# Will this change to a Trainium2 kernel pass its check?

The kernel runs 3 model parts in a row (jina, sd15, granite350) on the 8 cores of one Trainium2 chip. It is written with Tile and Bass and kept as a source tree under src/, which a build step joins into one file. The check builds it, runs it in the instruction-level simulator with the race detector on, and compares the outputs with a reference. The source before the change passes.

## The change

~~~diff
--- a/src/common/stream.py
+++ b/src/common/stream.py
@@ -1,3 +1,7 @@
+def blocks(tensor, dst, src, width=256):
+    n = dst.shape[-1]
+    cut = lambda ap, a: ap[:, a : min(n, a + width)] if len(ap.shape) == 2 else ap[:, :, a : min(n, a + width)]
+    return [(tensor, cut(dst, a), cut(src, a)) for a in range(0, n, width)]
 class Stream:
     def __init__(self, k):
         self.k = k
--- a/src/granite/load.py
+++ b/src/granite/load.py
@@ -1,3 +1,4 @@
+from src.common.stream import blocks
 from src.granite.config import PAIRS
 TILED = "(t p) c -> p t c"
 STEP = PAIRS // 4
@@ -13,5 +14,5 @@
 def weights(k, names, after):
     t = k.granite
     tensors = {"q": t.wq, "k": t.wk, "v": t.wv, "o": t.wo, "gate": t.w_gate, "up": t.w_up, "down": t.w_down}
-    k.stream.load("g_load_w", [_weight(k, tensors[x], x) for x in names], after=after)
+    k.stream.load("g_load_w", [load for x in names for load in blocks(*_weight(k, tensors[x], x))], after=after)
 
--- a/src/jina/attend.py
+++ b/src/jina/attend.py
@@ -50,20 +50,15 @@
         s.dve(k.dve.tensor_scalar(out=diag[:], in0=k.const.eye[:], scalar1=t.inv[b][:], scalar2=None, op0=ALU.mult))
 def turn(k, u):
     t, b, b4, b5, pt, diag = k.jina, u.b, k.ps.b4, k.ps.b5, k.jina.pt[u.d], k.jina.diag[u.d]
-    with Section(k, "j_turn", pt, b4) as s:
+    with Section(k, "j_turn", pt) as s:
         at = lambda j: slice(128 * j, 128 * j + 128)
-        for j in range(4):
-            last = mm.turn(k, b4[:, at(j)], t.p[b][:, at(j)], diag[:])
-        n = s.pe(last)
-        k.act.wait_ge(s.PE, n)
-        s.act(k.act.copy(out=pt[:, 0:512], in_=b4[:]))
-        for j in range(2):
-            last = mm.turn(k, b5[:, at(j)], t.p[b][:, at(4 + j)], diag[:])
-        s.out(s.PE, s.pe(last), t.p[b], diag, b5)
-def leave(k, u):
-    pt, b5 = k.jina.pt[u.d], k.ps.b5
-    with Section(k, "j_leave", pt, b5) as s:
-        s.dve(k.dve.tensor_copy(out=pt[:, 512:768], in_=b5[:, 0:256]))
+        for bank, first, count in ((b4, 0, 4), (b5, 4, 2)):
+            for j in range(count):
+                last = mm.turn(k, bank[:, at(j)], t.p[b][:, at(first + j)], diag[:])
+            n = s.pe(last)
+            k.act.wait_ge(s.PE, n)
+            s.out(s.ACT, s.act(k.act.copy(out=pt[:, 128 * first : 128 * (first + count)], in_=bank[:, 0 : 128 * count])), bank)
+        s.out(s.PE, n, t.p[b], diag)
 def mix(k, u):
     t, p, pt, half = k.jina, u.p, k.jina.pt[u.d], u.p.part.half
     bank = k.ps.b6 if u.c == 2 else k.ps.b7
@@ -77,11 +72,7 @@
         blocks = 128 // half
         dst = p.mix[:, blocks * u.i : blocks * (u.i + 1), :]
         split = lambda ap: ap.rearrange("p (s i) -> p s i", i=half)
-        if u.c == 1:
-            k.act.wait_ge(s.PE, n)
-            s.act(k.act.activation(out=dst[:, :, 0:half], in_=split(bank[:, 0:128]), func=ACT.Identity, bias=vectors.column(k, "jina_b_v", 0, 128)))
-        else:
-            k.dve.wait_ge(s.PE, n)
-            bias = vectors.column(k, "jina_b_v", 1, 64)
-            s.dve(k.dve.tensor_scalar(out=dst[0:64, :, half : 2 * half], in0=split(out), scalar1=bias, scalar2=None, op0=ALU.add))
+        k.act.wait_ge(s.PE, n)
+        part, src, rows = (dst[:, :, 0:half], bank[:, 0:128], 128) if u.c == 1 else (dst[0:64, :, half : 2 * half], out, 64)
+        s.act(k.act.activation(out=part, in_=split(src), func=ACT.Identity, bias=vectors.column(k, "jina_b_v", u.c - 1, rows)))
 
--- a/src/jina/load.py
+++ b/src/jina/load.py
@@ -1,4 +1,5 @@
 from concourse import bass
+from src.common.stream import blocks
 TILED = "(t p) c -> p t c"
 def _weight(k, w, x):
     return w, w[:], k.ins[f"jina_w_{x}"][:, :].rearrange(TILED, p=128)
@@ -22,7 +23,8 @@
             loads.append((t.xo, t.xo[at : at + p.half, :], rows[bass.ds(k.pid, 1), parity][0]))
             at += p.half
     wo = ins["jina_w_o"][:, :].rearrange("(g r) f -> r g f", r=192)
-    loads += [(t.wo_ab, t.wo_ab[:], wo[0:128]), (t.wo_c, t.wo_c[0:64], wo[128:192])]
-    loads += [_weight(k, w, x) for w, x in ((t.w_gate, "gate"), (t.w_up, "up"), (t.w_down, "down"))]
+    loads += blocks(t.wo_ab, t.wo_ab[:], wo[0:128]) + blocks(t.wo_c, t.wo_c[0:64], wo[128:192])
+    for w, x in ((t.w_gate, "gate"), (t.w_up, "up"), (t.w_down, "down")):
+        loads += blocks(*_weight(k, w, x))
     k.stream.load("j_load_own", loads)
 
--- a/src/jina/qkv.py
+++ b/src/jina/qkv.py
@@ -24,9 +24,13 @@
         for f in range(6):
             last = mm.turn(k, bank[:, 128 * f : 128 * f + 128], t.x[i][:, 128 * f : 128 * f + 128], k.const.eye[:])
         n = s.pe(last)
-        k.dve.wait_ge(s.PE, n)
-        src = bank[:, 0:768].rearrange("p (f r) -> p f r", f=6)
-        free.append((s.DVE, s.dve(k.dve.tensor_copy(out=t.x_t[:, :, 128 * i : 128 * i + 128], in_=src))))
+        dst, src = t.x_t[:, :, 128 * i : 128 * i + 128], bank[:, 0:768].rearrange("p (f r) -> p f r", f=6)
+        if i % 2:
+            k.act.wait_ge(s.PE, n)
+            free.append((s.ACT, s.act(k.act.copy(out=dst, in_=src))))
+        else:
+            k.dve.wait_ge(s.PE, n)
+            free.append((s.DVE, s.dve(k.dve.tensor_copy(out=dst, in_=src))))
 def _features(k, ps, w, lo, hi, n):
     t = k.jina
     for a in range(0, n, 512):
--- a/src/schedule.py
+++ b/src/schedule.py
@@ -88,8 +88,6 @@
             j_attend.scores(k, u[n + 1], pair[(n + 1) % 2])
         if n < 9:
             j_attend.weigh(k, u[n], pair[n % 2])
-        if n >= 2:
-            j_attend.leave(k, u[n - 2])
         if 1 <= n < 10:
             j_attend.invert(k, u[n - 1])
             j_attend.turn(k, u[n - 1])
@@ -109,8 +107,8 @@
     exchange.scatter(k, rest.mix_in[:], rest.mix[:], "side")
     ffn.table(k, ffn.TANH)
     j_mixer.add_bias(k, crit)
-    s_memory.make(k)
-    warm(k, ps.P0, 5)
+    _keys(k, 6, (ps.P0, 0), (ps.b4, 0), (ps.b5, 0))
+    warm(k, ps.P0, 3)
     there = token.new(k)
     banks = (ps.b7[:], 0), (ps.P1[:, 0:512], 0), (ps.P1[:, 512:1024], 1)
     ffn.whole(k, j_mixer.net(k, crit), (ps.P1, ps.b6, ps.b7), banks, there)
@@ -118,9 +116,8 @@
     g_load.past_keys(k, 1, None)
     ffn.table(k, ffn.LOGS)
     exchange.scatter(k, crit.sums[:], crit.all[:])
+    s_memory.make(k)
     exchange.gather(k, k.sd15.cross[:], k.sd15.pack[:], "side")
-    j_mixer.project(k, rest)
-    norm.center(k, j_mixer.job(k, rest, "a"))
     vectors.make(k, 1, ps.b4)
     j_mixer.total(k, crit)
     g_load.weights(k, "q", token.drop(k))
@@ -132,14 +129,13 @@
     drip = lambda n: lambda: _drip(k, n)
     _norm(k, s_own.first_job(k, crit.y_t), lambda: warm(k, ps.P1, 3, 512), lambda: None)
     exchange.gather(k, every, t.h[:].rearrange(FLAT))
-    norm.finish(k, j_mixer.job(k, rest, "a"))
+    j_mixer.project(k, rest)
+    norm.layer(k, j_mixer.job(k, rest, "a"))
     exchange.gather(k, rest.all[:], rest.x1_b[:].rearrange(FLAT), "side")
     s_own.residual(k, crit.y_t)
-    rows_out.turn(k, crit.y_t, crit.y, 6, 32, ps.P0)
-    turn(3)()
     s_own.scores(k)
     g_load.weights(k, "kv", token.drop(k))
-    turn(3)()
+    turn(4)()
     s_own.values(k)
     exchange.scatter(k, sums, every)
     k.drip = ffn.drip(k, j_mixer.net(k, rest))
@@ -148,7 +144,7 @@
     ffn.table(k, ffn.LOGS)
     s_cross.total(k)
     g_load.weights(k, "o", token.drop(k))
-    _norm(k, s_cross.job(k, "c"), drip(3), lambda: None)
+    norm.layer(k, s_cross.job(k, "c"))
     s_cross.add_bias(k, "sd15_b_co")
     s_cross.scores(k)
     ffn.table(k, ffn.TANH)
@@ -157,18 +153,19 @@
     ffn.table(k, ffn.LOGS)
     s_cross.project(k)
     g_keys.rotation(k)
-    _norm(k, s_cross.job(k, "m"), drip(3), lambda: None)
+    norm.layer(k, s_cross.job(k, "m"))
+    rows_out.turn(k, crit.y_t, crit.y, 6, 32, ps.P0)
     exchange.gather(k, every, t.h[:].rearrange(FLAT))
     rows_out.send(k, "j_crit", crit.y, 32, 768, k.outs[0][0:256, :])
     ffn.table(k, ffn.TANH)
     s_cross.add_bias(k, "sd15_b_down")
     j_mixer.add_bias(k, rest)
-    drip(9)()
+    drip(12)()
     there = token.new(k)
     ffn.whole(k, s_feed.net(k), (ps.P1, ps.b6, ps.b7), ((ps.b7[:], 0), (ps.P1[:, 0:512], 0), (ps.P1[:, 512:1024], 1)), there)
     g_load.past_values(k, 0, 3, there)
     exchange.scatter(k, sums, every)
-    drip(9)()
+    drip(12)()
     ffn.table(k, ffn.LOGS)
     s_feed.total(k)
     g_load.past_values(k, 3, 4, token.drop(k))
@@ -177,16 +174,16 @@
     t, ps, rest, crit = k.granite, k.ps, k.jina.rest, k.jina.crit
     every, sums = t.all[:, :, 0:128], t.sums[:, :, 0:128]
     g_project.start(k, k.sd15.y_t)
-    _keys(k, 4, (ps.P0, 0), (ps.b7, 0))
+    _keys(k, 2, (ps.P0, 0), (ps.b7, 0))
     norm.rms(k, g_project.job(k, "a"))
     _keys(k, 2, (ps.P0, 0), (ps.b7, 0))
     g_project.project(k)
-    _keys(k, 4, (ps.P0, 0), (ps.b7, 0))
-    _drip(k, 4)
+    _keys(k, 2, (ps.P0, 0), (ps.b7, 0))
+    _drip(k, 3)
     g_attend.scores(k)
-    _drip(k, 5)
+    _drip(k, 6)
     g_attend.weights(k)
-    _drip(k, 60)
+    _drip(k, 9)
     exchange.scatter(k, rest.sums[:], rest.all[:], "side")
     g_attend.values(k)
     rows_out.turn(k, k.sd15.y_t, k.sd15.y, 5, 32, ps.P0)
--- a/src/sd15/load.py
+++ b/src/sd15/load.py
@@ -1,3 +1,4 @@
+from src.common.stream import blocks
 TILED = "(t p) c -> p t c"
 def memory(k):
     t, ins = k.sd15, k.ins
@@ -12,11 +13,11 @@
 def cross(k, after):
     t, (_, _, cq) = k.sd15, _weight(k, k.sd15.wcq, "cq")
     co = k.ins["sd15_w_co"][:, :].rearrange("(h e) c -> e h c", h=8)
-    k.stream.load("s_load_cross", [(t.wcq, t.wcq[:, :, 0:640], cq), (t.wco, t.wco[:], co)], after=after)
+    k.stream.load("s_load_cross", blocks(t.wcq, t.wcq[:, :, 0:640], cq) + blocks(t.wco, t.wco[:], co), after=after)
 def feed(k, after):
     t, down = k.sd15, k.ins["sd15_w_down"]
-    k.stream.load("s_load_feed", [
-        _weight(k, t.w_gate, "gate"), _weight(k, t.w_up, "up"),
-        (t.w_down, t.w_down[:, 0:2, :], down[0:256, :].rearrange(TILED, p=128)), (t.w_down, t.w_down[0:64, 2, :], down[256:320, :]),
-    ], after=after)
+    loads = [*blocks(*_weight(k, t.w_gate, "gate")), *blocks(*_weight(k, t.w_up, "up"))]
+    loads += blocks(t.w_down, t.w_down[:, 0:2, :], down[0:256, :].rearrange(TILED, p=128))
+    loads += blocks(t.w_down, t.w_down[0:64, 2, :], down[256:320, :])
+    k.stream.load("s_load_feed", loads, after=after)
 
~~~

## Review

The change alters load splitting, the jina attend turn and mix, and the schedule. This look asks which files exist in src/.

~~~text
$ wc -l src/*
    1 src/NAME
  206 src/build.py
   51 src/common/arena.py
   46 src/common/consts.py
   11 src/common/ctx.py
   12 src/common/exchange.py
  117 src/common/ffn.py
    7 src/common/mm.py
   51 src/common/norm.py
   19 src/common/rows_out.py
   27 src/common/section.py
   19 src/common/softmax.py
   26 src/common/stream.py
   10 src/common/token.py
   40 src/common/vectors.py
    7 src/common/warm.py
   89 src/granite/attend.py
    9 src/granite/config.py
   31 src/granite/feed.py
   36 src/granite/keys.py
   16 src/granite/load.py
   34 src/granite/plan.py
   46 src/granite/project.py
   86 src/jina/attend.py
   22 src/jina/config.py
   27 src/jina/load.py
   55 src/jina/mixer.py
   55 src/jina/plan.py
   57 src/jina/qkv.py
    8 src/main.py
  208 src/schedule.py
   12 src/sd15/config.py
   69 src/sd15/cross.py
   20 src/sd15/feed.py
   21 src/sd15/load.py
   20 src/sd15/memory.py
   77 src/sd15/own.py
   33 src/sd15/plan.py
 1681 total
~~~

The listing shows 38 source files, with src/schedule.py at 208 lines. This look asks what the second part of the schedule issues between the attention loop and the sd15 phases.

~~~text
$ cat -n src/schedule.py | sed -n '80,159p'
80	        next(k.drip, None)
81	def _attention(k):
82	    crit, rest = k.jina.crit, k.jina.rest
83	    u = j_attend.units(crit, 0) + j_attend.units(rest, 3)
84	    pair = (k.ps.P0, k.ps.P1)
85	    j_attend.scores(k, u[0], pair[0])
86	    for n in range(11):
87	        if n < 8:
88	            j_attend.scores(k, u[n + 1], pair[(n + 1) % 2])
89	        if n < 9:
90	            j_attend.weigh(k, u[n], pair[n % 2])
91	        if n >= 2:
92	            j_attend.leave(k, u[n - 2])
93	        if 1 <= n < 10:
94	            j_attend.invert(k, u[n - 1])
95	            j_attend.turn(k, u[n - 1])
96	        if n >= 2:
97	            j_attend.mix(k, u[n - 2])
98	        if n == 4:
99	            exchange.scatter(k, crit.mix_in[:], crit.mix[:])
100	def _jina(k):
101	    t, ps = k.jina, k.ps
102	    crit, rest = t.crit, t.rest
103	    k.keys = g_keys.drip(k)
104	    next(k.keys)
105	    _attention(k)
106	    j_mixer.project(k, crit)
107	    _norm(k, j_mixer.job(k, crit, "a"), lambda: warm(k, ps.P1, 3, 512), lambda: warm(k, ps.P1, 2, 512))
108	    exchange.gather(k, crit.all[:], crit.x1_b[:].rearrange(FLAT))
109	    exchange.scatter(k, rest.mix_in[:], rest.mix[:], "side")
110	    ffn.table(k, ffn.TANH)
111	    j_mixer.add_bias(k, crit)
112	    s_memory.make(k)
113	    warm(k, ps.P0, 5)
114	    there = token.new(k)
115	    banks = (ps.b7[:], 0), (ps.P1[:, 0:512], 0), (ps.P1[:, 512:1024], 1)
116	    ffn.whole(k, j_mixer.net(k, crit), (ps.P1, ps.b6, ps.b7), banks, there)
117	    s_load.feed(k, there)
118	    g_load.past_keys(k, 1, None)
119	    ffn.table(k, ffn.LOGS)
120	    exchange.scatter(k, crit.sums[:], crit.all[:])
121	    exchange.gather(k, k.sd15.cross[:], k.sd15.pack[:], "side")
122	    j_mixer.project(k, rest)
123	    norm.center(k, j_mixer.job(k, rest, "a"))
124	    vectors.make(k, 1, ps.b4)
125	    j_mixer.total(k, crit)
126	    g_load.weights(k, "q", token.drop(k))
127	    _norm(k, j_mixer.job(k, crit, "m"), lambda: warm(k, ps.P1, 3, 512), lambda: None)
128	def _sd15(k):
129	    t, ps, rest, crit = k.sd15, k.ps, k.jina.rest, k.jina.crit
130	    every, sums = t.all[:, :, 0:160], t.sums[:, :, 0:160]
131	    turn = lambda n: lambda: _keys(k, n, (ps.P0, 0), (ps.b4, 0), (ps.b5, 0))
132	    drip = lambda n: lambda: _drip(k, n)
133	    _norm(k, s_own.first_job(k, crit.y_t), lambda: warm(k, ps.P1, 3, 512), lambda: None)
134	    exchange.gather(k, every, t.h[:].rearrange(FLAT))
135	    norm.finish(k, j_mixer.job(k, rest, "a"))
136	    exchange.gather(k, rest.all[:], rest.x1_b[:].rearrange(FLAT), "side")
137	    s_own.residual(k, crit.y_t)
138	    rows_out.turn(k, crit.y_t, crit.y, 6, 32, ps.P0)
139	    turn(3)()
140	    s_own.scores(k)
141	    g_load.weights(k, "kv", token.drop(k))
142	    turn(3)()
143	    s_own.values(k)
144	    exchange.scatter(k, sums, every)
145	    k.drip = ffn.drip(k, j_mixer.net(k, rest))
146	    ffn.table(k, ffn.TANH)
147	    drip(9)()
148	    ffn.table(k, ffn.LOGS)
149	    s_cross.total(k)
150	    g_load.weights(k, "o", token.drop(k))
151	    _norm(k, s_cross.job(k, "c"), drip(3), lambda: None)
152	    s_cross.add_bias(k, "sd15_b_co")
153	    s_cross.scores(k)
154	    ffn.table(k, ffn.TANH)
155	    drip(3)()
156	    s_cross.values(k)
157	    ffn.table(k, ffn.LOGS)
158	    s_cross.project(k)
159	    g_keys.rotation(k)
~~~

Lines 103 to 104 show g_keys.drip as the generator behind the key steps. This look asks how many steps it has and which key tiles each step uses.

~~~text
$ cat -n src/granite/keys.py | sed -n '1,36p'
1	import numpy as np
2	from concourse import mybir
3	from src.common import mm, vectors
4	from src.common.section import Section
5	ALU = mybir.AluOpType
6	def drip(k):
7	    t, eye = k.granite, k.const.eye
8	    bank, at = yield
9	    for i in range(16):
10	        past, keys, first = t.past[i // 4], t.keys[i // 4], 4 * (i % 4)
11	        with Section(k, "g_keys", past, keys, eye, bank) as s:
12	            for j in range(4):
13	                last = mm.turn(k, bank[:, at + 128 * j : at + 128 * j + 128], past[:, first + j, :], eye[:])
14	            n = s.pe(last)
15	            dst, src = keys[:, first : first + 4, :].rearrange("p i c -> p (i c)"), bank[:, at : at + 512]
16	            if i % 2:
17	                k.act.wait_ge(s.PE, n)
18	                s.act(k.act.copy(out=dst, in_=src))
19	            else:
20	                k.dve.wait_ge(s.PE, n)
21	                s.dve(k.dve.tensor_copy(out=dst, in_=src))
22	        bank, at = yield
23	def shift_table(k):
24	    shift = np.zeros((128, 128), np.float32)
25	    for e in range(128):
26	        shift[e, e + 32 if e % 64 < 32 else e - 32] = 1.0 if e % 64 < 32 else -1.0
27	    table = k.nc.inline_tensor(shift, name="shift_table")
28	    k.stream.load("g_load_shift", [(k.granite.shift, k.granite.shift[:], table[:, :])])
29	def rotation(k):
30	    t, c = k.granite, k.const
31	    cos, sin = (vectors.column(k, f"granite350_{x}") for x in ("cos", "sin"))
32	    with Section(k, "g_rotation", t.rot, t.shift, t.q2, c.eye, c.vec[1]) as s:
33	        d = s.dve(k.dve.tensor_scalar(out=t.shift[:], in0=t.shift[:], scalar1=sin, scalar2=None, op0=ALU.mult))
34	        k.dve.wait_ge(s.DVE, d)
35	        s.dve(k.dve.scalar_tensor_tensor(out=t.rot[:], in0=c.eye[:], scalar=cos, in1=t.shift[:], op0=ALU.mult, op1=ALU.add))
36	        s.dve(k.dve.memset(t.q2[:], 0.0))
~~~

The diff moves several tiles' last readers. This look asks how the arena places tiles.

~~~text
$ cat -n src/common/arena.py | sed -n '1,51p'
1	from types import SimpleNamespace
2	from concourse import mybir
3	F32, BF16 = mybir.dt.float32, mybir.dt.bfloat16
4	SIZE = 212768
5	BANK = 512
6	KB = 1024
7	MAP = {
8	    "const": (0, 6),
9	    "jina_weights": (6, 27),
10	    "granite_feed": (6, 12),
11	    "tokens": (33, 0.25),
12	    "jina_rows": (33.25, 59.75),
13	    "jina_attn": (93, 66),
14	    "sd15_rows": (93, 6.25),
15	    "granite_past": (99.25, 16),
16	    "granite_wq": (119, 16),
17	    "granite_wo": (135, 16),
18	    "granite_wkv": (151, 8),
19	    "sd15_weights": (159, 31),
20	    "granite_values": (159, 16),
21	    "granite_rows": (176, 13),
22	    "granite_rotation": (206, 1.75),
23	    "granite_keys": (190, 16),
24	    "sd15_memory": (190, 6),
25	}
26	class Region:
27	    def __init__(self, arena, start, size):
28	        self.arena, self.start, self.size, self.used = arena, start, size, 0
29	    def place(self, name, shape, dtype=BF16):
30	        nbytes = 4 if dtype == F32 else 2
31	        for n in shape[1:]:
32	            nbytes *= n
33	        at = self.used
34	        self.used = -(-(at + nbytes) // 32) * 32
35	        assert self.used <= self.size, f"{name}: {self.used} bytes, the region has {self.size}"
36	        return self.arena.nc.alloc_sbuf_tensor_at(name, list(shape), dtype, offset=self.arena.base + self.start + at)
37	class Arena:
38	    def __init__(self, nc):
39	        self.nc = nc
40	        self.base = -(-nc.sbuf_base // 32) * 32
41	        nc.alloc_sbuf_tensor("arena", [128, SIZE], mybir.dt.uint8)
42	        self.ps = SimpleNamespace()
43	        for i in range(2):
44	            setattr(self.ps, f"P{i}", nc.alloc_psum_tensor(f"P{i}", [128, 2 * BANK], F32))
45	        for i in range(4, 8):
46	            setattr(self.ps, f"b{i}", nc.alloc_psum_tensor(f"b{i}", [128, BANK], F32))
47	        self.consts, self.tokens = self.region("const"), self.region("tokens")
48	    def region(self, name, skip=0):
49	        start, size = (int(n * KB) for n in MAP[name])
50	        assert start + size <= SIZE, name
51	        return Region(self, start + skip, size - skip)
~~~

The diff moves j_mixer.project for rest behind the sd15 gather. This look asks which banks and tiles the mixer uses.

~~~text
$ cat -n src/jina/mixer.py | sed -n '1,55p'
1	from types import SimpleNamespace
2	from concourse import mybir
3	from src.common import ffn, mm, vectors
4	from src.common.section import Section
5	from src.jina.config import D, EPS, TILES
6	ACT, ALU = mybir.ActivationFunctionType, mybir.AluOpType
7	def banks(k, p):
8	    return (k.ps.P1, k.ps.b6) if p.part.first == 0 else (k.ps.P0, k.ps.b5)
9	def own_rows(k):
10	    t, bank, eye = k.jina, k.ps.P1, k.const.eye
11	    with Section(k, "j_own", t.xo, t.xo_t, bank, eye, k.const.vec[0]) as s:
12	        for m in range(TILES):
13	            last = mm.turn(k, bank[:, 128 * m : 128 * m + 96], t.xo[:, 128 * m : 128 * m + 128], eye[0:96, 0:96])
14	        n = s.pe(last)
15	        k.dve.wait_ge(s.PE, n)
16	        view = bank[:, 0:768].rearrange("p (m r) -> p m r", m=TILES)[:, :, 0:96]
17	        s.dve(k.dve.tensor_tensor(out=t.xo_t[:], in0=view, in1=vectors.columns(k, "jina_b_o", TILES, 96), op=ALU.add))
18	def _added(k, s, p, n, base):
19	    rows = p.part.rows
20	    view = banks(k, p)[0][:, 0 : TILES * rows].rearrange("p (m r) -> p m r", m=TILES)
21	    k.dve.wait_ge(s.PE, n)
22	    for out in (p.z_b, p.z):
23	        d = s.dve(k.dve.tensor_tensor(out=out[:], in0=view, in1=base, op=ALU.add))
24	        s.out(s.DVE, d, out)
25	def project(k, p):
26	    t, rows, half = k.jina, p.part.rows, p.part.half
27	    wide, _ = banks(k, p)
28	    first = 0 if p.part.first == 0 else 32
29	    with Section(k, "j_project", t.wo_ab, t.wo_c, t.xo_t, p.mix_in, wide) as s:
30	        for m in range(TILES):
31	            cols = slice(128 * m, 128 * m + 128)
32	            ab = ((t.wo_ab[:, g, cols], p.mix_in[:, 2 * g : 2 * g + 2, 0:half]) for g in range(4))
33	            c = ((t.wo_c[:, g, cols], p.mix_in[:, 2 * g : 2 * g + 2, half : 2 * half]) for g in range(4))
34	            last = mm.acc(k, wide[:, rows * m : rows * m + rows], (*ab, *c))
35	        _added(k, s, p, s.pe(last), t.xo_t[:, :, first : first + rows])
36	def job(k, p, x):
37	    outs = [(p.x1_b[:], p.x1_b), (p.x1[:], p.x1)] if x == "a" else [(p.y_t[:], p.y_t)]
38	    return SimpleNamespace(
39	        z=p.z[:], z_b=p.z_b[:], src=(p.z, p.z_b), bank=banks(k, p)[1], t=p, tiles=TILES, n=p.part.rows, dim=D,
40	        gain=f"jina_g_{x}", bias=f"jina_b_{x}", eps=EPS, outs=outs,
41	    )
42	def add_bias(k, p):
43	    with Section(k, "j_bias_down", p.x1, k.const.vec[0]) as s:
44	        s.dve(k.dve.tensor_tensor(out=p.x1[:], in0=p.x1[:], in1=vectors.columns(k, "jina_b_down", TILES, p.part.rows), op=ALU.add))
45	def total(k, p):
46	    wide, _ = banks(k, p)
47	    with Section(k, "j_total", p.sums, p.x1, wide, k.const.eye) as s:
48	        _added(k, s, p, s.pe(ffn.total(k, p.sums, wide[:, 0 : TILES * p.part.rows])), p.x1[:])
49	def net(k, p):
50	    t = k.jina
51	    x = p.all[:].rearrange("p r (m i) -> p m r i", m=TILES)
52	    return SimpleNamespace(
53	        name="jina", act="gelu", tiles=TILES, widths=(128, 128, 128), n=8 * p.part.rows, x=lambda f: x[:, f], every=p.all,
54	        gate=t.w_gate, up=t.w_up, down=t.w_down, tmp=p.big, hid=p.hid, out=x,
55	    )
~~~

MAP puts granite_keys and sd15_memory both at 190 KB, and the change sends six key steps before s_memory.make. This look asks which sd15 tiles lie there.

~~~text
$ cat -n src/sd15/plan.py | sed -n '1,33p'
1	from types import SimpleNamespace
2	from src.common.arena import F32
3	from src.sd15.config import D, HEADS, KEYS, MEM, ROWS, TILES, WIDTH
4	def place(arena, jina):
5	    t = SimpleNamespace(all=jina.crit.all, sums=jina.crit.sums, big=jina.crit.big, hid=jina.crit.hid, y=jina.y_s)
6	    w = arena.region("sd15_weights")
7	    t.wcq = w.place("s_wcq", [128, TILES, D + 48])
8	    t.wco = w.place("s_wco", [WIDTH, HEADS, D])
9	    t.wq, t.wk, t.wv = (w.place(f"s_w{x}", [128, TILES, WIDTH]) for x in "qkv")
10	    t.wo = w.place("s_wo", [WIDTH, D])
11	    t.w_gate, t.w_up = (w.place(f"s_w_{x}", [128, TILES, 320]) for x in ("gate", "up"))
12	    t.w_down = w.place("s_w_down", [128, 3, D])
13	    m = arena.region("sd15_memory")
14	    t.mem, t.mem_t = m.place("s_mem", [128, 768]), m.place("s_mem_t", [128, 6, 128])
15	    t.wck, t.wcv = (m.place(f"s_wc{x}", [128, 6, WIDTH]) for x in "kv")
16	    t.pack = m.place("s_pack", [128, MEM + WIDTH])
17	    t.cross = arena.consts.place("s_cross", [128, 8, MEM + WIDTH])
18	    _rows(t, arena.region("sd15_rows"))
19	    _attention(t, arena.region("jina_rows", jina.crit.scratch))
20	    return t
21	def _attention(t, r):
22	    t.qk, t.v_t = r.place("s_qk", [WIDTH, 2 * KEYS]), r.place("s_v_t", [WIDTH, KEYS])
23	    t.v = r.place("s_v", [128, 2, WIDTH])
24	    t.p, t.pt = r.place("s_p", [128, 2, KEYS]), r.place("s_pt", [128, 2, KEYS])
25	    t.mix = r.place("s_mix", [WIDTH, KEYS])
26	def _rows(t, r):
27	    t.x = r.place("s_x", [128, TILES, ROWS], F32)
28	    t.c, t.w = (r.place(f"s_{x}", [128, TILES, ROWS], F32) for x in "cw")
29	    t.h, t.q, t.z_b, t.y_t = (r.place(f"s_{x}", [128, TILES, ROWS]) for x in ("h", "q", "z_b", "y_t"))
30	    t.r = r.place("s_r", [128, 2, ROWS], F32)
31	    t.diag = [r.place(f"s_diag{i}", [128, 128]) for i in range(2)]
32	    t.low, t.neg, t.sum, t.inv = (r.place(f"s_{x}", [128, 2], F32) for x in ("low", "neg", "sum", "inv"))
33	    t.cross_q, t.cross_mix = (r.place(f"s_cross_{x}", [WIDTH, HEADS * ROWS]) for x in ("q", "mix"))
~~~

The plan places s_mem, s_mem_t, s_wck, s_wcv and s_pack in the region at 190 KB. This look asks which granite tiles share these bytes.

~~~text
$ cat -n src/granite/plan.py | sed -n '1,34p'
1	from types import SimpleNamespace
2	from src.common.arena import F32
3	from src.granite.config import B, D, HEADS, KV, PAIRS, TILES
4	def place(arena, jina):
5	    t = SimpleNamespace(all=jina.crit.all, sums=jina.crit.sums, big=jina.crit.big, hid=jina.crit.hid)
6	    t.wq = arena.region("granite_wq").place("g_wq", [128, TILES, D])
7	    w = arena.region("granite_wkv")
8	    t.wk, t.wv = (w.place(f"g_w{x}", [128, TILES, 256]) for x in "kv")
9	    f = arena.region("granite_feed")
10	    t.w_gate, t.w_up = (f.place(f"g_w_{x}", [128, TILES, 256]) for x in ("gate", "up"))
11	    t.w_down = f.place("g_w_down", [128, 2, D])
12	    past, keys, values = (arena.region(f"granite_{x}") for x in ("past", "keys", "values"))
13	    cut = lambda r, x: [r.place(f"g_{x}{i}", [128, PAIRS // 4, 128]) for i in range(4)]
14	    t.past = cut(past, "past")
15	    t.keys = cut(keys, "keys")
16	    t.values = cut(values, "values")
17	    t.wo = arena.region("granite_wo").place("g_wo", [128, TILES, D])
18	    r = arena.region("granite_rotation")
19	    t.rot, t.shift = r.place("g_rot", [128, 128]), r.place("g_shift", [128, 128], F32)
20	    t.q2 = r.place("g_q2", [128, 2, B, HEADS])
21	    _rows(t, arena.region("granite_rows"))
22	    return t
23	def _rows(t, r):
24	    t.x, t.w = (r.place(f"g_{x}", [128, TILES, B], F32) for x in "xw")
25	    t.q, t.h, t.mix, t.y_t = (r.place(f"g_{x}", [128, TILES, B]) for x in ("q", "h", "mix", "y_t"))
26	    t.r = r.place("g_r", [128, 2, B], F32)
27	    t.qkv = r.place("g_qkv", [128, 12, B])
28	    t.k_new, t.v_new = (r.place(f"g_{x}_new", [64, B, KV], F32) for x in "kv")
29	    t.prod = r.place("g_prod", [64, B * HEADS])
30	    t.st, t.pt = r.place("g_st", [128, 512]), r.place("g_pt", [128, 2, B, HEADS])
31	    t.diag = [r.place(f"g_diag{i}", [128, 128]) for i in range(2)]
32	    t.low, t.high = r.place("g_low", [128, 2], F32), r.place("g_high", [128, 2])
33	    t.p_new, t.inv, t.add, t.odd = (r.place(f"g_{x}", [64, B * HEADS], F32) for x in ("p_new", "inv", "add", "odd"))
34	    t.y = r.place("g_y", [B, D])
~~~

g_keys0 starts at 190 KB; s_mem starts there too. Hazards: key copies over s_mem, and the step counts. This look asks what s_memory.make reads.

~~~text
$ cat -n src/sd15/memory.py | sed -n '1,20p'
1	from src.common import mm
2	from src.common.section import Section
3	from src.sd15.config import MEM, WIDTH
4	def make(k):
5	    t, eye, wide, b4 = k.sd15, k.const.eye, k.ps.P0, k.ps.b4
6	    with Section(k, "s_memory", t.mem, t.mem_t, t.wck, t.wcv, t.pack, eye, wide, b4) as s:
7	        z = s.dve(k.dve.memset(t.pack[:], 0.0))
8	        for f in range(6):
9	            last = mm.turn(k, wide[:, 128 * f : 128 * f + 128], t.mem[:, 128 * f : 128 * f + 128], eye[:])
10	        n = s.pe(last)
11	        k.dve.wait_ge(s.PE, n)
12	        d = s.dve(k.dve.tensor_copy(out=t.mem_t[:], in_=wide[:, 0:768].rearrange("p (f r) -> p f r", f=6)))
13	        k.pe.wait_ge(s.DVE, d)
14	        keys, values = b4[0:WIDTH, 0:MEM], b4[:, MEM : MEM + WIDTH]
15	        mm.acc(k, keys, ((t.wck[:, f, :], t.mem_t[:, f, :]) for f in range(6)))
16	        n = s.pe(mm.acc(k, values, ((t.mem_t[:, f, :], t.wcv[:, f, :]) for f in range(6))))
17	        k.dve.wait_ge(s.PE, n)
18	        k.dve.wait_ge(s.DVE, z)
19	        s.dve(k.dve.tensor_copy(out=t.pack[0:WIDTH, 0:MEM], in_=keys))
20	        s.dve(k.dve.tensor_copy(out=t.pack[:, MEM : MEM + WIDTH], in_=values))
~~~

s_memory.make reads s_mem at line 9. This look asks where lib/ names a check on reads of another tensor's bytes.

~~~text
$ grep -rnE '(read of|reads|reading) (bytes|memory|a tensor|data|SBUF|PSUM).*(other|another|since|reused|written)|different tensor|another (tensor|tile)'"'"'s|clobbered|reads_of_other|wrong_tensor|last wr(ote|itten) (by|through)' lib/concourse
(library or docs, not printed)
~~~

The grep pointed to lib/concourse/bass_interp_rust.pyi line 461. Whether the drip step counts suffice depends on ffn.drip. This look asks how many steps ffn.drip yields and which bank each uses.

~~~text
$ cat -n src/common/ffn.py | sed -n '40,117p'
40	def _silu(k, s, net, m, gate, up, at):
41	    w, n = net.widths[m], net.n
42	    g, _, u = (v[0:w, 0:n] for v in net.tmp[m % len(net.tmp)])
43	    k.act.wait_ge(s.PE, at)
44	    a = s.act(k.act.activation(out=u, in_=gate[0:w], func=ACT.Tanh, scale=0.5))
45	    k.dve.wait_ge(s.ACT, a)
46	    d = s.dve(k.dve.scalar_tensor_tensor(out=g, in0=u, scalar=1.0, in1=gate[0:w], op0=ALU.add, op1=ALU.mult))
47	    k.dve.wait_ge(s.DVE, d)
48	    return s.dve(k.dve.tensor_tensor(out=net.hid[m][0:w, 0:n], in0=g, in1=up[0:w], op=ALU.mult))
49	def whole(k, net, tensors, acc, token=None):
50	    ps, n, units = k.ps, net.n, len(net.widths)
51	    banks = (ps.P1[:, 0:512], ps.P1[:, 512:1024], ps.b6[:])
52	    with Section(k, "ffn", *used(k, net, range(units)), net.down, *tensors, *([token] if token else [])) as s:
53	        at = []
54	        for m in range(units):
55	            gate, up = banks[m][:, 0:n], banks[m][:, n : 2 * n]
56	            _acc(k, net, net.gate, m, gate)
57	            p = s.pe(_acc(k, net, net.up, m, up))
58	            if token and m == 1:
59	                s.dve(k.dve.memset(token[:], 0.0))
60	            at.append(_silu(k, s, net, m, gate, up, p) if net.act == "silu" else _up(k, s, net, m, up, p, *_gate(k, s, net, m, gate, p)))
61	        per, done = 512 // n, [0] * len(acc)
62	        for h in range(units):
63	            k.pe.wait_ge(s.DVE, at[h])
64	            for i, (bank, free) in enumerate(acc):
65	                if free > h:
66	                    continue
67	                tiles = range(per * i, min(per * i + per, net.tiles))
68	                for unit in range(done[i], h + 1):
69	                    last = _sums(k, net, unit, tiles, bank)
70	                done[i] = h + 1
71	                if h == units - 1:
72	                    _leave(k, s, net, tiles, bank, s.pe(last), i % 2 == 0)
73	def _sums(k, net, unit, tiles, bank):
74	    n, w = net.n, net.widths[unit]
75	    for i, m in enumerate(tiles):
76	        last = k.pe.matmul(
77	            bank[:, n * i : n * i + n], lhsT=net.down[0:w, unit, 128 * m : 128 * m + 128], rhs=net.hid[unit][0:w, 0:n],
78	            start=unit == 0 and i == 0, stop=unit == len(net.widths) - 1, skip_group_check=True,
79	        )
80	    return last
81	def _leave(k, s, net, tiles, bank, at, on_act):
82	    src = bank[:, 0 : net.n * len(tiles)].rearrange("p (m r i) -> p m r i", m=len(tiles), r=8)
83	    dst = net.out[:, tiles[0] : tiles[-1] + 1]
84	    if at:
85	        (k.act if on_act else k.dve).wait_ge(s.PE, at)
86	    if on_act:
87	        return s.act(k.act.mul(dst, src, 0.5))
88	    return s.dve(k.dve.tensor_scalar(out=dst, in0=src, scalar1=0.5, scalar2=None, op0=ALU.mult))
89	def drip(k, net):
90	    ps = k.ps
91	    for m in range(len(net.widths)):
92	        for weights, bank, then in ((net.gate, ps.b4, _drip_gate), (net.up, ps.b5, _drip_up)):
93	            lo, w = sum(net.widths[:m]), net.widths[m]
94	            for f in range(net.tiles):
95	                with Section(k, "ffn_drip", net.every, weights, bank) as s:
96	                    s.pe(k.pe.matmul(bank[0:w], lhsT=weights[:, f, lo : lo + w], rhs=net.x(f), start=f == 0, stop=f == net.tiles - 1, skip_group_check=True))
97	                if f == net.tiles - 1:
98	                    then(k, net, m)
99	                yield
100	    for m in range(net.tiles):
101	        bank = (ps.b4, ps.b5)[m % 2]
102	        for unit in range(len(net.widths)):
103	            with Section(k, "ffn_drip", net.hid[unit], net.down, bank) as s:
104	                s.pe(_sums(k, net, unit, (m,), bank[:]))
105	            if unit == len(net.widths) - 1:
106	                with Section(k, "ffn_leave", net.every, bank) as s:
107	                    _leave(k, s, net, (m,), bank[:], None, m % 2 == 0)
108	            yield
109	def _drip_gate(k, net, m):
110	    g, q, u = net.tmp[m % len(net.tmp)]
111	    with Section(k, "ffn_gate", g, q, u, vectors.tile_of(k, f"{net.name}_b_gate"), k.ps.b4) as s:
112	        _gate(k, s, net, m, k.ps.b4[:], None)
113	def _drip_up(k, net, m):
114	    with Section(k, "ffn_up", *net.tmp[m % len(net.tmp)], net.hid[m], vectors.tile_of(k, f"{net.name}_b_up"), k.ps.b5) as s:
115	        _up(k, s, net, m, k.ps.b5[:], None, None, None)
116	def total(k, parts, out):
117	    return mm.acc(k, out, ((k.const.eye[:], parts[:, r, :]) for r in range(8)))
~~~

ffn.drip yields 3 x 2 x 6 + 6 x 3 = 54 steps and the new drips add 9+3+12+12+3+6+9 = 54. The changed schedule calls norm.layer. This look asks whether norm.layer exists and who uses s_mem, keys and memory functions.

~~~text
$ grep -rnE 'def layer|def center|def finish|t\.mem\b|t\.wck|t\.wcv|s_memory\.make|s_load\.memory|k\.keys|t\.keys|_keys\(' src
src/schedule.py:66:    s_load.memory(k)
src/schedule.py:74:    g_load.past_keys(k, 0, None)
src/schedule.py:75:def _keys(k, n, *banks):
src/schedule.py:77:        k.keys.send(banks[i % len(banks)])
src/schedule.py:103:    k.keys = g_keys.drip(k)
src/schedule.py:104:    next(k.keys)
src/schedule.py:112:    s_memory.make(k)
src/schedule.py:118:    g_load.past_keys(k, 1, None)
src/schedule.py:131:    turn = lambda n: lambda: _keys(k, n, (ps.P0, 0), (ps.b4, 0), (ps.b5, 0))
src/schedule.py:180:    _keys(k, 4, (ps.P0, 0), (ps.b7, 0))
src/schedule.py:182:    _keys(k, 2, (ps.P0, 0), (ps.b7, 0))
src/schedule.py:184:    _keys(k, 4, (ps.P0, 0), (ps.b7, 0))
src/common/norm.py:9:def center(k, j):
src/common/norm.py:28:def finish(k, j):
src/common/norm.py:38:def layer(k, j):
src/sd15/plan.py:14:    t.mem, t.mem_t = m.place("s_mem", [128, 768]), m.place("s_mem_t", [128, 6, 128])
src/sd15/plan.py:15:    t.wck, t.wcv = (m.place(f"s_wc{x}", [128, 6, WIDTH]) for x in "kv")
src/sd15/memory.py:6:    with Section(k, "s_memory", t.mem, t.mem_t, t.wck, t.wcv, t.pack, eye, wide, b4) as s:
src/sd15/memory.py:9:            last = mm.turn(k, wide[:, 128 * f : 128 * f + 128], t.mem[:, 128 * f : 128 * f + 128], eye[:])
src/sd15/memory.py:15:        mm.acc(k, keys, ((t.wck[:, f, :], t.mem_t[:, f, :]) for f in range(6)))
src/sd15/memory.py:16:        n = s.pe(mm.acc(k, values, ((t.mem_t[:, f, :], t.wcv[:, f, :]) for f in range(6))))
src/sd15/load.py:4:    loads = [(t.mem, t.mem[:], ins["sd15_mem"][:, :])]
src/sd15/load.py:5:    loads += [(w, w[:], ins[f"sd15_w_{x}"][:, :].rearrange(TILED, p=128)) for w, x in ((t.wck, "ck"), (t.wcv, "cv"))]
src/granite/plan.py:15:    t.keys = cut(keys, "keys")
src/granite/attend.py:16:    with Section(k, "g_scores", *t.keys, t.q2, t.prod, t.st, *t.diag, t.low, t.high, c.eye, c.ones, ps.P1, ps.b6, ps.b7) as s:
src/granite/attend.py:21:            last = k.pe.matmul(out[:, :, b, heads], lhsT=t.keys[i // 16][:, i % 16, :], rhs=t.q2[:, :, b, heads], start=i == 0, stop=False, skip_group_check=True)
src/granite/load.py:9:def past_keys(k, half, after):
src/granite/keys.py:10:        past, keys, first = t.past[i // 4], t.keys[i // 4], 4 * (i % 4)
~~~

The grep shows s_mem read at src/sd15/memory.py line 9 and one load of it from schedule line 66; norm.layer exists. The earlier lookup pointed to bass_interp_rust.pyi line 461. This look asks what the default read check there covers.

~~~text
$ cat -n lib/concourse/bass_interp_rust.pyi | sed -n '445,475p'
(library or docs, not printed)
~~~

The stub shows the default check raising on bytes last written through another tensor. The key copies land from 190 KB on before s_memory.make reads s_mem there. Not opened: src/jina/qkv.py, src/sd15/own.py, src/sd15/cross.py and the token file. Will the run raise at that read?

## Verdict

1. The change adds _keys(k, 6, ...) where s_memory.make stood (schedule.py line 112) and moves s_memory.make behind the scatter of crit.sums (line 120).
2. MAP in arena.py puts granite_keys and sd15_memory both at 190 KB. s_mem is the first tile there, 768 x 2 = 1536 bytes. g_keys0 is also first.
3. keys.py lines 10 to 21: each step copies 4 x 128 x 2 = 1024 bytes, so six steps write 6144 bytes and s_mem is covered.
4. Before, program order guarded this: s_memory.make preceded the first _keys. Now the contents are not restored; s_load.memory is called once, at line 66.
5. memory.py line 9 then reads s_mem, whose bytes were last written through g_keys0. The simulator stub, line 461, raises on such a read by default.
6. Closed: ffn.drip yields 36 + 18 = 54 steps, and the drips sum to 9+3+12+12+3+6+9 = 54; key steps 6+4+2+2+2 = 16; norm.layer exists.
7. Open, likely harmless: the ACT copies in qkv.turn, and the token order.

Forecast: bad read.

## The check

~~~text
tile_stack_jina_sd15_granite350.py: 36 modules, 1512 lines
E   concourse.bass_interp.WorkerFailure: Worker process crashed during simulation: 1 (exit code 1), 2 (exit code 1), 3 (exit code 1), 4 (exit code 1), 5 (exit code 1), 6 (exit code 1), 7 (exit code 1), 8 (exit code 1)
E   Worker 1 raised RuntimeError: Attempt to read data for sbuf tensor timed_kernel/s_mem_205 (id: 118) accessed memory that's potentially conflicting with
E     - timed_kernel/g_keys0_243 (debug: Some(OpDebugInfo(OpDebugInfoData { op_name: None, tensorizer_id: None, filename: Some("tile_stack_jina_sd15_granite350.py"), lineno: Some(39), bass_funcname: Some("common_arena__Region.place"), kernel_name: Some("test_tile_stack_jina_sd15_granite350:timed_kernel"), 
E    [len(self.mem_ids) = 195]
E   caused by RuntimeError: in instruction I-1369: OpDebugInfo(OpDebugInfoData { op_name: None, tensorizer_id: None, filename: Some("tile_stack_jina_sd15_granite350.py"), lineno: Some(201), bass_funcname: Some("common_mm__turn"), kernel_name: Some("test_tile_stack_jina_sd15_granite350:timed_kernel"), 
E   (The other workers' errors are in this exception's `raised`, and on stderr.)
1 failed
~~~

## Finding the cause

The answer is yes: the run raised on reading s_mem, with g_keys0 named as the conflict. s_pack starts at 4992 bytes in the same region and is read by exchange.gather later. This look asks how that gather names its source tile.

~~~text
$ cat -n src/common/exchange.py | sed -n '1,12p'
1	GROUP = [list(range(8))]
2	def _send(k, out, mine, stream, **pattern):
3	    with k.tc.collective(replica_groups=GROUP, shared_outs=[out], sems=1, stream=stream) as cc:
4	        (recv,) = cc.sems
5	        inc = cc.remote_dma_broadcast_einops(out, mine, remote_sem=recv, **pattern)
6	        cc.wait_inc(recv, inc, acquire=[out])
7	def gather(k, out, mine, stream=None):
8	    _send(k, out, mine, stream, repeat="R p f -> S p R f")
9	def gather_rows(k, out, mine, stream=None):
10	    _send(k, out, mine, stream, repeat="R p f -> S R p f")
11	def scatter(k, out, mine, stream=None):
12	    _send(k, out, mine, stream, rearrange="R p S f -> S p R f")
~~~

The failure names only s_mem and g_keys0; a cure by placement needs each region at 190 KB and each user of the key tiles. This look asks where src/ names the pack tile, the cross tile and these regions.

~~~text
$ grep -rnE '\bpack\b|\.cross\b|\.keys\b|granite_keys|sd15_memory|arena\.region' src
src/schedule.py:45:    j_load.keys(k)
src/schedule.py:61:    j_qkv.keys(k)
src/schedule.py:70:    s_load.cross(k, None)
src/schedule.py:77:        k.keys.send(banks[i % len(banks)])
src/schedule.py:101:    k.keys = g_keys.drip(k)
src/schedule.py:102:    next(k.keys)
src/schedule.py:120:    exchange.gather(k, k.sd15.cross[:], k.sd15.pack[:], "side")
src/common/arena.py:23:    "granite_keys": (190, 16),
src/common/arena.py:24:    "sd15_memory": (190, 6),
src/jina/plan.py:6:    _attention(t, arena.region("jina_attn"))
src/jina/plan.py:7:    w = arena.region("jina_weights")
src/jina/plan.py:11:    r = arena.region("jina_rows")
src/sd15/cross.py:35:    with Section(k, "s_cross", t.h, t.wcq, t.cross, t.cross_q, t.low, t.neg, t.sum, t.inv, k.const.eye, ps.P1) as s:
src/sd15/cross.py:44:            last = k.pe.matmul(two[32 * j : 32 * j + 32, MEM * g : MEM * g + MEM], lhsT=_head(t.cross_q, h), rhs=t.cross[0:WIDTH, h, 0:MEM], start=True, stop=True, tile_position=(0, 32 * j))
src/sd15/cross.py:52:    with Section(k, "s_cross_values", t.cross, t.cross_mix, t.p, t.pt, *t.diag, ps.P1, ps.b6) as s:
src/sd15/cross.py:60:            last = k.pe.matmul(_head(mix, h), lhsT=t.cross[:, h, MEM : MEM + WIDTH], rhs=t.pt[:, 0, 32 * h : 32 * h + 32], start=True, stop=True)
src/sd15/plan.py:6:    w = arena.region("sd15_weights")
src/sd15/plan.py:13:    m = arena.region("sd15_memory")
src/sd15/plan.py:16:    t.pack = m.place("s_pack", [128, MEM + WIDTH])
src/sd15/plan.py:17:    t.cross = arena.consts.place("s_cross", [128, 8, MEM + WIDTH])
src/sd15/plan.py:18:    _rows(t, arena.region("sd15_rows"))
src/sd15/plan.py:19:    _attention(t, arena.region("jina_rows", jina.crit.scratch))
src/sd15/memory.py:6:    with Section(k, "s_memory", t.mem, t.mem_t, t.wck, t.wcv, t.pack, eye, wide, b4) as s:
src/sd15/memory.py:7:        z = s.dve(k.dve.memset(t.pack[:], 0.0))
src/sd15/memory.py:19:        s.dve(k.dve.tensor_copy(out=t.pack[0:WIDTH, 0:MEM], in_=keys))
src/sd15/memory.py:20:        s.dve(k.dve.tensor_copy(out=t.pack[:, MEM : MEM + WIDTH], in_=values))
src/granite/plan.py:6:    t.wq = arena.region("granite_wq").place("g_wq", [128, TILES, D])
src/granite/plan.py:7:    w = arena.region("granite_wkv")
src/granite/plan.py:9:    f = arena.region("granite_feed")
src/granite/plan.py:12:    past, keys, values = (arena.region(f"granite_{x}") for x in ("past", "keys", "values"))
src/granite/plan.py:15:    t.keys = cut(keys, "keys")
src/granite/plan.py:17:    t.wo = arena.region("granite_wo").place("g_wo", [128, TILES, D])
src/granite/plan.py:18:    r = arena.region("granite_rotation")
src/granite/plan.py:21:    _rows(t, arena.region("granite_rows"))
src/granite/attend.py:16:    with Section(k, "g_scores", *t.keys, t.q2, t.prod, t.st, *t.diag, t.low, t.high, c.eye, c.ones, ps.P1, ps.b6, ps.b7) as s:
src/granite/attend.py:21:            last = k.pe.matmul(out[:, :, b, heads], lhsT=t.keys[i // 16][:, i % 16, :], rhs=t.q2[:, :, b, heads], start=i == 0, stop=False, skip_group_check=True)
src/granite/keys.py:10:        past, keys, first = t.past[i // 4], t.keys[i // 4], 4 * (i % 4)
~~~

The printed message lists eight crashed workers and gives the error of worker 1 alone. This look asks whether check.log names conflicts other than s_mem with g_keys0.

~~~text
$ grep -rnE 'raised RuntimeError|potentially conflicting|- timed_kernel/' check.log
33:RuntimeError: Attempt to read data for sbuf tensor timed_kernel/s_mem_205 (id: 118) accessed memory that's potentially conflicting with
53:RuntimeError: Attempt to read data for sbuf tensor timed_kernel/s_mem_205 (id: 118) accessed memory that's potentially conflicting with
73:RuntimeError: Attempt to read data for sbuf tensor timed_kernel/s_mem_205 (id: 118) accessed memory that's potentially conflicting with
93:RuntimeError: Attempt to read data for sbuf tensor timed_kernel/s_mem_205 (id: 118) accessed memory that's potentially conflicting with
113:RuntimeError: Attempt to read data for sbuf tensor timed_kernel/s_mem_205 (id: 118) accessed memory that's potentially conflicting with
133:RuntimeError: Attempt to read data for sbuf tensor timed_kernel/s_mem_205 (id: 118) accessed memory that's potentially conflicting with
153:RuntimeError: Attempt to read data for sbuf tensor timed_kernel/s_mem_205 (id: 118) accessed memory that's potentially conflicting with
173:RuntimeError: Attempt to read data for sbuf tensor timed_kernel/s_mem_205 (id: 118) accessed memory that's potentially conflicting with
190:E   Worker 1 raised RuntimeError: Attempt to read data for sbuf tensor timed_kernel/s_mem_205 (id: 118) accessed memory that's potentially conflicting with
191:E     - timed_kernel/g_keys0_243 (debug: Some(OpDebugInfo(OpDebugInfoData { op_name: None, tensorizer_id: None, filename: Some("tile_stack_jina_sd15_granite350.py"), lineno: Some(39), bass_funcname: Some("common_arena__Region.place"), kernel_name: Some("test_tile_stack_jina_sd15_g
~~~

The key steps must still hit the right tiles in the schedule as changed. This look asks where the first six steps, s_memory.make, the side gather and the next key steps stand.

~~~text
$ cat -n src/schedule.py | sed -n '98,142p'
98	def _jina(k):
99	    t, ps = k.jina, k.ps
100	    crit, rest = t.crit, t.rest
101	    k.keys = g_keys.drip(k)
102	    next(k.keys)
103	    _attention(k)
104	    j_mixer.project(k, crit)
105	    _norm(k, j_mixer.job(k, crit, "a"), lambda: warm(k, ps.P1, 3, 512), lambda: warm(k, ps.P1, 2, 512))
106	    exchange.gather(k, crit.all[:], crit.x1_b[:].rearrange(FLAT))
107	    exchange.scatter(k, rest.mix_in[:], rest.mix[:], "side")
108	    ffn.table(k, ffn.TANH)
109	    j_mixer.add_bias(k, crit)
110	    _keys(k, 6, (ps.P0, 0), (ps.b4, 0), (ps.b5, 0))
111	    warm(k, ps.P0, 3)
112	    there = token.new(k)
113	    banks = (ps.b7[:], 0), (ps.P1[:, 0:512], 0), (ps.P1[:, 512:1024], 1)
114	    ffn.whole(k, j_mixer.net(k, crit), (ps.P1, ps.b6, ps.b7), banks, there)
115	    s_load.feed(k, there)
116	    g_load.past_keys(k, 1, None)
117	    ffn.table(k, ffn.LOGS)
118	    exchange.scatter(k, crit.sums[:], crit.all[:])
119	    s_memory.make(k)
120	    exchange.gather(k, k.sd15.cross[:], k.sd15.pack[:], "side")
121	    vectors.make(k, 1, ps.b4)
122	    j_mixer.total(k, crit)
123	    g_load.weights(k, "q", token.drop(k))
124	    _norm(k, j_mixer.job(k, crit, "m"), lambda: warm(k, ps.P1, 3, 512), lambda: None)
125	def _sd15(k):
126	    t, ps, rest, crit = k.sd15, k.ps, k.jina.rest, k.jina.crit
127	    every, sums = t.all[:, :, 0:160], t.sums[:, :, 0:160]
128	    turn = lambda n: lambda: _keys(k, n, (ps.P0, 0), (ps.b4, 0), (ps.b5, 0))
129	    drip = lambda n: lambda: _drip(k, n)
130	    _norm(k, s_own.first_job(k, crit.y_t), lambda: warm(k, ps.P1, 3, 512), lambda: None)
131	    exchange.gather(k, every, t.h[:].rearrange(FLAT))
132	    j_mixer.project(k, rest)
133	    norm.layer(k, j_mixer.job(k, rest, "a"))
134	    exchange.gather(k, rest.all[:], rest.x1_b[:].rearrange(FLAT), "side")
135	    s_own.residual(k, crit.y_t)
136	    s_own.scores(k)
137	    g_load.weights(k, "kv", token.drop(k))
138	    turn(4)()
139	    s_own.values(k)
140	    exchange.scatter(k, sums, every)
141	    k.drip = ffn.drip(k, j_mixer.net(k, rest))
142	    ffn.table(k, ffn.TANH)
~~~

The schedule shows the six key steps at line 110, s_memory.make at line 119, the pack gather at line 120 and the next four key steps at line 138; the printed lines of check.log hold eight failed reads of s_mem and name no tensor but g_keys0 as the conflict. Placing sd15_memory at 200 KB keeps that order. Will the six steps then leave the memory tiles intact?

The message names a read of s_mem through mm.turn that finds bytes last written through g_keys0. MAP in arena.py (lines 23 and 24) starts granite_keys and sd15_memory both at 190 KB, so s_mem (768 x 2 = 1536 bytes) lies in g_keys0 (16 x 128 x 2 = 4096 bytes). s_load.memory fills s_mem early (schedule line 66 before the change). Then _keys(k, 6, ...) at line 110 copies 6 x 1024 = 6144 bytes into 190 KB to 196 KB, and s_memory.make at line 119 reads s_mem afterwards. In program order the key copies stand between that load and that read, so the loaded memory is gone. The change set this off by putting the key steps at line 110 and moving s_memory.make to line 119; before it, s_memory.make came first.

~~~diff
--- a/src/common/arena.py
+++ b/src/common/arena.py
@@ -21,7 +21,7 @@
     "granite_rows": (176, 13),
     "granite_rotation": (206, 1.75),
     "granite_keys": (190, 16),
-    "sd15_memory": (190, 6),
+    "sd15_memory": (200, 6),
 }
 class Region:
     def __init__(self, arena, start, size):
~~~

The check likely passes. The memory tiles now lie at 200 KB to 206 KB, the first six key steps write 190 KB to 196 KB, and the steps that reach g_keys2 and g_keys3 follow s_memory.make and the gather of s_pack, so s_mem is read intact.

~~~text
tile_stack_jina_sd15_granite350.py: 36 modules, 1512 lines
Relative error of output 0 in the simulator: 3.980e-03
Relative error of output 1 in the simulator: 7.099e-03
Relative error of output 2 in the simulator: 7.398e-03
1 passed
~~~

## Why

In src/common/arena.py, MAP started both granite_keys and sd15_memory at 190 KB, so s_mem (1536 bytes) lay inside g_keys0 (4096 bytes). The change put six key steps at line 110 of src/schedule.py and s_memory.make at line 119. The first two steps write 2048 bytes from 190 KB on, which covers s_mem, so its loaded contents were gone before s_memory.make read them. The check failed on a read of s_mem, and worker 1's message names g_keys0. Moving only sd15_memory to 200 KB, with the changed schedule kept, passed.

In these runs, the program order that failed had key steps write s_mem's bytes between its load and s_memory.make; in the source before the change and in the version that passed, s_memory.make preceded every key step that writes those bytes.

Read before the verdict: src/schedule.py:80-159, src/granite/keys.py:1-36, src/common/arena.py:1-51, src/jina/mixer.py:1-55, src/sd15/plan.py:1-33, src/granite/plan.py:1-34, src/sd15/memory.py:1-20, src/common/ffn.py:40-117, lib/concourse/bass_interp_rust.pyi:445-475.
